# Will this change to a Trainium2 kernel pass its check?

The kernel runs 3 model parts in a row (whispe, codegen350, persimmon) on the 8 cores of one Trainium2 chip. It is written with Tile and Bass and kept as a source tree under src/, which a build step joins into one file. The check builds it, runs it in the instruction-level simulator with the race detector on, and compares the outputs with a reference. The source before the change passes.

## The change

~~~diff
--- a/src/common/attention.py
+++ b/src/common/attention.py
@@ -38,7 +38,7 @@
             for i in range(2):
                 out = rows[:, h, i * PARTS : (i + 1) * PARTS]
                 k.nc.tensor.matmul(out, lhsT=self.nmax[c][:, h, i : i + 1], rhs=k.consts.ident[:], start=True, stop=True)
-        k.nc.vector.tensor_copy(out=self.q[HEAD : HEAD + 1, :, at], in_=rows)
+        k.nc.scalar.copy(out=self.q[HEAD : HEAD + 1, :, at], in_=rows)
     def weights(self, c, h, pair):
         k, nc = self.k, self.k.nc
         ps = k.banks.f32(f"{self.tag}_st", self._next("st"))
--- a/src/schedule.py
+++ b/src/schedule.py
@@ -26,7 +26,7 @@
 from src.whispe import plan as w_plan
 from src.whispe import qkv as w_qkv
 STAGES = (
-    "start", "w.norm", "w.qkv", "w.values", "w.attend", "w.out", "w.up", "w.down", "w.hand", "c.norm", "w.late", "c.qkv", 
+    "start", "w.norm", "w.qkv", "w.attend", "w.out", "w.up", "w.down", "w.hand", "c.norm", "w.late", "c.qkv", 
     "c.attend", "c.up", "c.down", "w.last", "c.hand", "p.norm", "c.late", "p.up", "p.down", "p.finish", "end",
 )
 LEAD, TRAIL = range(4), range(4, 6)
@@ -42,9 +42,9 @@
     for one in (w_qkv.load, w_out.load, w_hand.load, c_norm.load, c_hand.load, p_finish.load):
         one(k, group)
     k.nc.scalar.preload_act_table_set(EXP_SET)
-    k.stream.run(w_plan.LOADS)
+    k.stream.run(w_plan.LOADS[:3])
     k.stream.small(k.nc.sync, group)
-    k.stream.run(c_plan.LOADS)
+    k.stream.run(w_plan.LOADS[3:] + c_plan.LOADS)
     for one in (w_up.load, c_up.load, p_up.load):
         one(k)
     w_attend.prepare(k)
--- a/src/whispe/attend.py
+++ b/src/whispe/attend.py
@@ -17,7 +17,7 @@
     view = side.rearrange("p (s j t) -> p j s t", s=8, t=16)
     j = 2 * c if lead else 0
     return view[:, j : j + 2]
-def send(k, rows, n):
+def send(k, rows):
     src = k["w.mix"][:, 8 * rows.start : 8 * rows.stop]
     k.exchange.scatter(mixed(k, rows.start, rows.stop), src, "R p (S c) -> S p R c")
 def emitter(k, c):
@@ -27,33 +27,28 @@
             out=own, in0=mixed_rows.rearrange(split, s=8, t=16), in1=rec.rearrange(split, s=8, t=16), op=ALU.mult
         )
     return emit
-def scores(a, c):
-    for i in (2 * c, 2 * c + 1):
-        for h in range(2):
-            a.scores(i, h)
-            yield
+ORDER = """
+    s00 s01 v0 s02 v1 s03 v2 s10 m0 f00 s11 f01 v3 s12 f02 v4 s13 f03 v5 f04 f05
+    m1 f10 s20 f11 s21 a0 f12 s22 f13 s23 f14 f15 a1 lead
+    m2 f20 f21 f22 f23 f24 f25 a2 trail
+"""
 def run(k):
     a = k["w.att"]
     k.take("w.mix")
-    ahead = [scores(a, c) for c in range(3)]
-    for n, _ in enumerate(ahead[0]):
-        if n:
-            qkv.values(k, n - 1, 3 + n)
-    fills = [(h, pair) for pair in range(3) for h in range(2)]
-    def some(c, which):
-        for h, pair in fills[which]:
-            a.weights(c, h, pair)
-            if c < 2:
-                next(ahead[c + 1], None)
-    a.max_row(0)
-    some(0, slice(0, 2))
-    for c in range(3):
-        some(c, slice(2, 6))
-        if c < 2:
-            a.max_row(c + 1)
-            some(c + 1, slice(0, 2))
-        a.values(c, emitter(k, c))
-        if c == 1:
-            send(k, LEAD, 64)
-    send(k, TRAIL, 32)
+    for step in ORDER.split():
+        kind, (c, n) = step[0], (int(step[1]), int(step[-1])) if step[1].isdigit() else (0, 0)
+        if step == "lead":
+            send(k, LEAD)
+        elif step == "trail":
+            send(k, TRAIL)
+        elif kind == "s":
+            a.scores(2 * c + n // 2, n % 2)
+        elif kind == "v":
+            qkv.values(k, n, 7 if n == 1 else 6)
+        elif kind == "m":
+            a.max_row(c)
+        elif kind == "f":
+            a.weights(c, n % 2, n // 2)
+        else:
+            a.values(c, emitter(k, c))
 
--- a/src/whispe/plan.py
+++ b/src/whispe/plan.py
@@ -9,7 +9,7 @@
 WEIGHTS = [
     Buffer("w.wq", (128, 8, 128), BF16, "start", "w.qkv"),
     Buffer("w.wk", (128, 8, 128), BF16, "start", "w.qkv"),
-    Buffer("w.wv", (128, 8, 128), BF16, "start", "w.values"),
+    Buffer("w.wv", (128, 8, 128), BF16, "start", "w.attend"),
     Buffer("w.wo", (128, 8, 1024), BF16, "start", "w.out"),
     Buffer("w.wup", (128, 8, 512), BF16, "start", "w.late"),
     Buffer("w.wdn", (128, 4, 1024), BF16, "start", "w.late"),
@@ -18,7 +18,7 @@
     Buffer("w.x", (128, 6, 1024), BF16, "start", "w.norm"),
     Buffer("w.xl", (128, 1024), BF16, "start", "w.out"),
     Buffer("w.junk", (128, 1024), BF16, "start", "w.norm"),
-    Buffer("w.h", (128, 8, 768), BF16, "w.norm", "w.values"),
+    Buffer("w.h", (128, 8, 768), BF16, "w.norm", "w.attend"),
     Buffer("w.q", (128, 2, 768), BF16, "start", "w.attend"),
     Buffer("w.k", (128, 2, 768), BF16, "start", "w.attend"),
     Buffer("w.v", (128, 2, 6, 128), BF16, "start", "w.attend"),
--- a/src/whispe/qkv.py
+++ b/src/whispe/qkv.py
@@ -25,16 +25,14 @@
                 nc.scalar.activation(out=out[:64, h, cols], in_=ps[rows], func=ACT.Identity, bias=b[rows, :])
             else:
                 nc.vector.tensor_scalar(out=out[:64, h, cols], in0=ps[rows], scalar1=b[rows, :], scalar2=None, op0=ALU.add)
-def values(k, third, bank):
+def values(k, i, bank):
     nc, v, h = k.nc, k["w.v"], k["w.h"]
     ps = k.banks.f32("w_v", bank)
-    for n in range(2):
-        i, out = 2 * third + n, ps[:, 0, n * PARTS : (n + 1) * PARTS]
-        add_row(k, out, "w.bv", slice(0, PARTS), start=True, stop=False)
-        for kb in range(8):
-            nc.tensor.matmul(out, lhsT=h[:, kb, i * PARTS : (i + 1) * PARTS], rhs=k["w.wv"][:, kb, :], start=False, stop=kb == 7)
-    got = ps[:, 0, : 2 * PARTS].rearrange("p (i n) -> p i n", i=2)
-    at = slice(2 * third, 2 * third + 2)
-    nc.scalar.copy(out=v[:, 0, at, :64], in_=got[:, :, :64])
-    nc.scalar.copy(out=v[:, 1, at, 64:], in_=got[:, :, 64:])
+    out = ps[:, 0, :PARTS]
+    add_row(k, out, "w.bv", slice(0, PARTS), start=True, stop=False)
+    for kb in range(8):
+        nc.tensor.matmul(out, lhsT=h[:, kb, i * PARTS : (i + 1) * PARTS], rhs=k["w.wv"][:, kb, :], start=False, stop=kb == 7)
+    for head in range(2):
+        at = slice(64 * head, 64 * head + 64)
+        nc.scalar.copy(out=v[:, head, i, at], in_=out[:, at])
 
~~~

## Review

The diff reorders the whisper attention, widens the lifetimes of w.wv and w.h to w.attend, and drops the stage w.values. First the hunk in src/schedule.py: what are STAGES and the load order?

~~~text
$ cat -n src/schedule.py | sed -n '1,80p'
1	from src.codegen350 import attend as c_attend
2	from src.codegen350 import config as c
3	from src.codegen350 import down as c_down
4	from src.codegen350 import ffn_up as c_up
5	from src.codegen350 import hand_over as c_hand
6	from src.codegen350 import norm_in as c_norm
7	from src.codegen350 import plan as c_plan
8	from src.codegen350 import qkv as c_qkv
9	from src.codegen350 import rotary as c_rotary
10	from src.common import landing
11	from src.common.norms import EXP_SET
12	from src.common.transpose import warm
13	from src.persimmon import down as p_down
14	from src.persimmon import ffn_up as p_up
15	from src.persimmon import finish as p_finish
16	from src.persimmon import fold as p_fold
17	from src.persimmon import norm_in as p_norm
18	from src.persimmon import plan as p_plan
19	from src.whispe import attend as w_attend
20	from src.whispe import config as w
21	from src.whispe import ffn_down as w_down
22	from src.whispe import ffn_up as w_up
23	from src.whispe import hand_over as w_hand
24	from src.whispe import norm_in as w_norm
25	from src.whispe import out_proj as w_out
26	from src.whispe import plan as w_plan
27	from src.whispe import qkv as w_qkv
28	STAGES = (
29	    "start", "w.norm", "w.qkv", "w.values", "w.attend", "w.out", "w.up", "w.down", "w.hand", "c.norm", "w.late", "c.qkv", 
30	    "c.attend", "c.up", "c.down", "w.last", "c.hand", "p.norm", "c.late", "p.up", "p.down", "p.finish", "end",
31	)
32	LEAD, TRAIL = range(4), range(4, 6)
33	C_LEAD, C_TRAIL = range(2, 4), range(2)
34	def shards():
35	    return {**w_plan.SHARDS, **c_plan.SHARDS, **p_plan.SHARDS}
36	def buffers(tables):
37	    weights = [*w_plan.WEIGHTS, *c_plan.WEIGHTS, *p_plan.WEIGHTS]
38	    return [*tables, *landing.BUFFERS, *weights, *w_plan.WORK, *c_plan.WORK, *p_plan.WORK]
39	def load(k):
40	    group = []
41	    w_norm.load(k)
42	    for one in (w_qkv.load, w_out.load, w_hand.load, c_norm.load, c_hand.load, p_finish.load):
43	        one(k, group)
44	    k.nc.scalar.preload_act_table_set(EXP_SET)
45	    k.stream.run(w_plan.LOADS)
46	    k.stream.small(k.nc.sync, group)
47	    k.stream.run(c_plan.LOADS)
48	    for one in (w_up.load, c_up.load, p_up.load):
49	        one(k)
50	    w_attend.prepare(k)
51	    k.take_rows("w.xl", w.MINE)
52	    k.consts.late()
53	def fold_weights(k, blocks):
54	    for fb in blocks:
55	        p_fold.weights(k, fb)
56	def behind_tile(k, j):
57	    if j:
58	        w_down.send(k, 0 if j == 1 else j, j + 1)
59	    if j < 3:
60	        p_fold.weights(k, 2 + j)
61	def nothing():
62	    pass
63	def run(k):
64	    w_norm.run(k, w_qkv.Projections(k).step)
65	    k.stream.run(p_plan.UP_LOADS)
66	    k.local_rows(k["w.xl"], k.ins["whispe_x"], w.TILES)
67	    c_rotary.load(k)
68	    p_norm.load(k)
69	    w_attend.run(k)
70	    k.consts.selectors()
71	    c_rotary.tables(k)
72	    w_out.prepare(k)
73	    fold = p_fold.Fold(k, 6)
74	    fold.step(4)
75	    w_out.project(k, w.LEAD, 2)
76	    fold.step(10)
77	    w_out.measure(k, w.LEAD)
78	    w_out.send(k, w.LEAD, 4, "e.h0", "w.hl0")
79	    w_out.keep(k, w.LEAD)
80	    w_out.project(k, w.TRAIL, 0)
~~~

STAGES at src/schedule.py 28-31 is an ordered list that buffers name as start and end; these lines do not show how placement uses it. LOADS, WORK and the wv and h buffers of the diff sit in src/whispe/plan.py: which buffers start at w.values or w.attend, and what are LOADS 0 to 2?

~~~text
$ cat -n src/whispe/plan.py | sed -n '1,75p'
1	from src.common.arena import Buffer
2	from src.common.stream import Load, blocked, tall, whole
3	from src.common.types import AXES, BF16
4	SHARDS = {
5	    "whispe_w_q": (None, AXES), "whispe_w_k": (None, AXES), "whispe_w_v": (None, AXES),
6	    "whispe_b_q": (AXES,), "whispe_b_k": (AXES,), "whispe_b_v": (AXES,),
7	    "whispe_w_up": (None, AXES), "whispe_b_up": (AXES,), "whispe_w_down": (AXES, None),
8	}
9	WEIGHTS = [
10	    Buffer("w.wq", (128, 8, 128), BF16, "start", "w.qkv"),
11	    Buffer("w.wk", (128, 8, 128), BF16, "start", "w.qkv"),
12	    Buffer("w.wv", (128, 8, 128), BF16, "start", "w.values"),
13	    Buffer("w.wo", (128, 8, 1024), BF16, "start", "w.out"),
14	    Buffer("w.wup", (128, 8, 512), BF16, "start", "w.late"),
15	    Buffer("w.wdn", (128, 4, 1024), BF16, "start", "w.late"),
16	]
17	WORK = [
18	    Buffer("w.x", (128, 6, 1024), BF16, "start", "w.norm"),
19	    Buffer("w.xl", (128, 1024), BF16, "start", "w.out"),
20	    Buffer("w.junk", (128, 1024), BF16, "start", "w.norm"),
21	    Buffer("w.h", (128, 8, 768), BF16, "w.norm", "w.values"),
22	    Buffer("w.q", (128, 2, 768), BF16, "start", "w.attend"),
23	    Buffer("w.k", (128, 2, 768), BF16, "start", "w.attend"),
24	    Buffer("w.v", (128, 2, 6, 128), BF16, "start", "w.attend"),
25	    Buffer("w.p", (128, 2, 2, 6, 256), BF16, "w.attend", "w.attend"),
26	    Buffer("w.mix", (128, 768), BF16, "w.attend", "w.out"),
27	    Buffer("w.hi", (128, 1024), BF16, "w.out", "w.last"),
28	    Buffer("w.lo", (128, 1024), BF16, "w.out", "w.last"),
29	    Buffer("w.z", (96, 1024), BF16, "w.out", "w.out"),
30	    Buffer("w.hl0", (128, 8, 64), BF16, "w.out", "w.late"),
31	    Buffer("w.hl1", (128, 8, 32), BF16, "w.out", "w.late"),
32	    Buffer("w.hid", (128, 4, 768), BF16, "w.up", "w.late"),
33	    Buffer("w.part", (128, 6, 1024), BF16, "w.down", "w.late"),
34	    Buffer("w.y", (128, 1024), BF16, "w.hand", "c.late"),
35	]
36	LOADS = [
37	    Load("w.wk", whole, blocked("whispe_w_k")),
38	    Load("w.wq", whole, blocked("whispe_w_q")),
39	    Load("w.wv", whole, blocked("whispe_w_v")),
40	    Load("w.wo", whole, tall("whispe_w_o")),
41	    Load("w.wup", whole, blocked("whispe_w_up")),
42	    Load("w.wdn", whole, tall("whispe_w_down")),
43	]
~~~

Placement of bytes by stage is still unseen after src/schedule.py. The diff removes the stage w.values and stretches w.wv and w.h to w.attend: which places in src/ name w.values, w.attend, STAGES, or define the stream, banks and placement classes?

~~~text
$ grep -rnE 'w\.values|"w\.attend"|STAGES|^class |def f32|def take|"w\.qkv"' src
src/main.py:26:        k = Kit(tc, tc.nc, ins, outs, Arena(sbuf, schedule.buffers(TABLES), schedule.STAGES), Banks(psum), small)
src/schedule.py:28:STAGES = (
src/schedule.py:29:    "start", "w.norm", "w.qkv", "w.values", "w.attend", "w.out", "w.up", "w.down", "w.hand", "c.norm", "w.late", "c.qkv", 
src/common/kit.py:3:class Kit:
src/common/kit.py:15:    def take(self, name):
src/common/kit.py:18:    def take_rows(self, name, used):
src/common/arena.py:6:class Buffer:
src/common/arena.py:35:class Arena:
src/common/arena.py:40:    def take(self, name):
src/common/banks.py:4:class Banks:
src/common/banks.py:7:    def f32(self, name, bank, count=1, parts=PARTS):
src/common/stream.py:5:class Load:
src/common/stream.py:9:class Stream:
src/common/consts.py:5:class Consts:
src/common/attention.py:5:class Attention:
src/common/ffn.py:7:class Up:
src/common/exchange.py:3:class Exchange:
src/common/norms.py:28:class RowNorm:
src/whispe/plan.py:10:    Buffer("w.wq", (128, 8, 128), BF16, "start", "w.qkv"),
src/whispe/plan.py:11:    Buffer("w.wk", (128, 8, 128), BF16, "start", "w.qkv"),
src/whispe/plan.py:12:    Buffer("w.wv", (128, 8, 128), BF16, "start", "w.values"),
src/whispe/plan.py:21:    Buffer("w.h", (128, 8, 768), BF16, "w.norm", "w.values"),
src/whispe/plan.py:22:    Buffer("w.q", (128, 2, 768), BF16, "start", "w.attend"),
src/whispe/plan.py:23:    Buffer("w.k", (128, 2, 768), BF16, "start", "w.attend"),
src/whispe/plan.py:24:    Buffer("w.v", (128, 2, 6, 128), BF16, "start", "w.attend"),
src/whispe/plan.py:25:    Buffer("w.p", (128, 2, 2, 6, 256), BF16, "w.attend", "w.attend"),
src/whispe/plan.py:26:    Buffer("w.mix", (128, 768), BF16, "w.attend", "w.out"),
src/whispe/qkv.py:8:class Projections:
src/persimmon/plan.py:6:    *(Buffer(f"p.wup{i}", (128, 4, 1024), BF16, "w.qkv", "p.up") for i in range(4)),
src/persimmon/fold.py:5:class Fold:
src/build.py:43:class Module:
src/codegen350/plan.py:20:    Buffer("c.angle", (128, 2, 4, 16), BF16, "start", "w.attend"),
src/codegen350/plan.py:21:    Buffer("c.wide", (128, 2, 4, 128), BF16, "w.attend", "w.attend"),
~~~

The grep showed w.wv and w.h are the two buffers ending at w.values, while w.p and w.mix start at w.attend, and Arena in src/common/arena.py takes STAGES from src/main.py 26. How does Arena place buffers, and what happens when they do not fit?

~~~text
$ cat -n src/common/arena.py | sed -n '1,75p'
1	from dataclasses import dataclass
2	from concourse import mybir
3	ALIGN = 64
4	LIMIT = 190 * 1024
5	@dataclass(frozen=True)
6	class Buffer:
7	    name: str
8	    shape: tuple
9	    dtype: object
10	    born: str
11	    dies: str
12	    @property
13	    def size(self):
14	        n = 4 if self.dtype == mybir.dt.float32 else 2
15	        for d in self.shape[1:]:
16	            n *= d
17	        return -(-n // ALIGN) * ALIGN
18	def pack(buffers, stages):
19	    at = {s: i for i, s in enumerate(stages)}
20	    placed, where = [], {}
21	    for b in buffers:
22	        lo, hi = at[b.born], at[b.dies]
23	        assert lo <= hi, f"{b.name} dies before it is born"
24	        busy = sorted((o, o + s) for o, s, l, h in placed if l <= hi and lo <= h)
25	        spot = 0
26	        for start, end in busy:
27	            if start - spot >= b.size:
28	                break
29	            spot = max(spot, end)
30	        assert spot + b.size <= LIMIT, f"{b.name}: no room at {spot} for {b.size} bytes"
31	        assert b.name not in where, f"{b.name} is listed twice"
32	        placed.append((spot, b.size, lo, hi))
33	        where[b.name] = spot
34	    return where
35	class Arena:
36	    def __init__(self, pool, buffers, stages):
37	        self.pool = pool
38	        self.buffers = {b.name: b for b in buffers}
39	        self.where = pack(buffers, stages)
40	    def take(self, name):
41	        b = self.buffers[name]
42	        return self.pool.tile(list(b.shape), b.dtype, offset=self.where[name], name=name.replace(".", "_"))
~~~

The diff replaces the copy of maximum rows in src/common/attention.py and reorders scores, weights, max_row and values: which banks and rotating buffers do these methods use, and on which engines?

~~~text
$ cat -n src/common/attention.py | sed -n '1,80p'
1	from src.common.types import ACT, ALU, AXIS, BF16, F32, PARTS
2	HEAD = 64
3	SCALE = 0.125
4	CHUNK = 256
5	class Attention:
6	    def __init__(self, k, tag, tokens, causal, banks):
7	        self.k, self.tag, self.tokens, self.causal, self.banks = k, tag, tokens, causal, dict(banks)
8	        self.q, self.kk, self.v, self.p = (k[f"{tag}.{x}"] for x in "qkvp")
9	        self.wide = 2 if tokens > 512 else 1
10	        self.turns = {"s": 0, "st": 0}
11	        self.nmax = {}
12	    def _next(self, ring):
13	        at = self.turns[ring]
14	        self.turns[ring] += 1
15	        return self.banks[ring][at % len(self.banks[ring])]
16	    def keys(self, c):
17	        return 2 * c + 2 if self.causal else self.tokens // PARTS
18	    def scores(self, i, h):
19	        k, nc = self.k, self.k.nc
20	        c, n = i // 2, self.tokens // self.wide
21	        if c not in self.nmax:
22	            self.nmax[c] = k.small.tile([PARTS, 2, 2], BF16, name=f"{self.tag}_nmax{c}", bufs=1)
23	        ps = k.banks.f32(f"{self.tag}_s", self._next("s"), self.wide)
24	        tile = slice(i * PARTS, (i + 1) * PARTS)
25	        live = min(n, PARTS * (i + 1)) if self.causal else n
26	        for b in range(self.wide):
27	            keys = slice(b * n, b * n + live)
28	            nc.tensor.matmul(ps[:, b, :live], lhsT=self.q[:, h, tile], rhs=self.kk[:, h, keys], start=True, stop=not self.causal)
29	        if self.causal:
30	            nc.tensor.matmul(ps[:, 0, tile], lhsT=k.consts.ident[:], rhs=k["k.mask_q"][:], start=False, stop=True)
31	        out = self.nmax[c][:, h, i % 2 : i % 2 + 1]
32	        nc.vector.tensor_reduce(out=out, in_=ps[:, :, :live], axis=AXIS.XY, op=ALU.max, negate=True)
33	    def max_row(self, c):
34	        k, at = self.k, slice(c * CHUNK, (c + 1) * CHUNK)
35	        ps = k.banks.f32(f"{self.tag}_row", self.banks["row"])
36	        rows = ps[HEAD : HEAD + 1, 0, :].rearrange("p (h n) -> p h n", h=2)
37	        for h in range(2):
38	            for i in range(2):
39	                out = rows[:, h, i * PARTS : (i + 1) * PARTS]
40	                k.nc.tensor.matmul(out, lhsT=self.nmax[c][:, h, i : i + 1], rhs=k.consts.ident[:], start=True, stop=True)
41	        k.nc.vector.tensor_copy(out=self.q[HEAD : HEAD + 1, :, at], in_=rows)
42	    def weights(self, c, h, pair):
43	        k, nc = self.k, self.k.nc
44	        ps = k.banks.f32(f"{self.tag}_st", self._next("st"))
45	        for n in range(2):
46	            i = 2 * pair + n
47	            lo = PARTS if self.causal and i == 2 * c + 1 else 0
48	            masked = self.causal and i >= 2 * c
49	            tile, at = slice(i * PARTS, (i + 1) * PARTS), ps[:, 0, CHUNK * n + lo : CHUNK * (n + 1)]
50	            queries = slice(c * CHUNK + lo, (c + 1) * CHUNK)
51	            nc.tensor.matmul(at, lhsT=self.kk[:, h, tile], rhs=self.q[:, h, queries], start=True, stop=not masked)
52	            if masked:
53	                nc.tensor.matmul(at[:, :PARTS], lhsT=k.consts.ident[:], rhs=k["k.mask_k"][:], start=False, stop=True)
54	        out = self.p[:, c % 2, h, 2 * pair : 2 * pair + 2, :].rearrange("p a n -> p (a n)")
55	        cut = CHUNK + PARTS if self.causal and pair == c else None
56	        if cut:
57	            nc.scalar.activation(out=out[:, :CHUNK], in_=ps[:, 0, :CHUNK], func=ACT.Exp, scale=SCALE)
58	            nc.scalar.activation(out=out[:, cut:], in_=ps[:, 0, cut:], func=ACT.Exp, scale=SCALE)
59	        else:
60	            nc.scalar.activation(out=out, in_=ps[:, 0, :], func=ACT.Exp, scale=SCALE)
61	    def values(self, c, emit):
62	        k, nc, last = self.k, self.k.nc, self.keys(c) - 1
63	        ps = k.banks.f32(f"{self.tag}_av", self.banks["av"])
64	        out = ps[:, 0, :].rearrange("p (h n) -> p h n", h=2)
65	        rec = k.small.tile([PARTS, CHUNK], F32, name=f"{self.tag}_rec")
66	        for h in range(2):
67	            for i in range(last + 1):
68	                lo = PARTS if self.causal and i == last else 0
69	                nc.tensor.matmul(
70	                    out[:, h, lo:], lhsT=self.v[:, h, i, :], rhs=self.p[:, c % 2, h, i, lo:], start=i == 0, stop=i == last
71	                )
72	        for h in range(2):
73	            mine, other = slice(HEAD * h, HEAD * h + HEAD), slice(HEAD - HEAD * h, PARTS - HEAD * h)
74	            nc.scalar.activation(out=rec[mine, :], in_=out[other, h, :], func=ACT.Ln)
75	        nc.scalar.activation(out=rec[:], in_=rec[:], func=ACT.Exp, scale=-1.0)
76	        for h in range(2):
77	            mine = slice(HEAD * h, HEAD * h + HEAD)
78	            emit(h, out[mine, h, :], rec[mine, :])
79	    def prepare(self):
80	        nc = self.k.nc
~~~

The diff rewrites run in src/whispe/attend.py and drops its generator of scores. What were the old order, the banks given to Attention and the tiles prepared before run?

~~~text
$ cat -n src/whispe/attend.py | sed -n '1,60p'
1	from src.common.attention import Attention
2	from src.common.landing import mixed
3	from src.common.types import ALU
4	from src.whispe import qkv
5	from src.whispe.config import LEAD, TOKENS, TRAIL
6	BANKS = {"s": (0, 2), "st": (4, 5), "av": 6, "row": 7}
7	def prepare(k):
8	    for x in "qkv":
9	        k.take(f"w.{x}")
10	    k.take("w.p")
11	    k.live["w.att"] = Attention(k, "w", TOKENS, False, BANKS)
12	    k["w.att"].prepare()
13	def owners(k, c):
14	    lead = c < 2
15	    n = 64 if lead else 32
16	    side = k["w.mix"][:, : 8 * 64] if lead else k["w.mix"][:, 8 * 64 :]
17	    view = side.rearrange("p (s j t) -> p j s t", s=8, t=16)
18	    j = 2 * c if lead else 0
19	    return view[:, j : j + 2]
20	def send(k, rows, n):
21	    src = k["w.mix"][:, 8 * rows.start : 8 * rows.stop]
22	    k.exchange.scatter(mixed(k, rows.start, rows.stop), src, "R p (S c) -> S p R c")
23	def emitter(k, c):
24	    def emit(h, mixed_rows, rec):
25	        own, split = owners(k, c)[64 * h : 64 * h + 64], "p (j s t) -> p j s t"
26	        k.nc.vector.tensor_tensor(
27	            out=own, in0=mixed_rows.rearrange(split, s=8, t=16), in1=rec.rearrange(split, s=8, t=16), op=ALU.mult
28	        )
29	    return emit
30	def scores(a, c):
31	    for i in (2 * c, 2 * c + 1):
32	        for h in range(2):
33	            a.scores(i, h)
34	            yield
35	def run(k):
36	    a = k["w.att"]
37	    k.take("w.mix")
38	    ahead = [scores(a, c) for c in range(3)]
39	    for n, _ in enumerate(ahead[0]):
40	        if n:
41	            qkv.values(k, n - 1, 3 + n)
42	    fills = [(h, pair) for pair in range(3) for h in range(2)]
43	    def some(c, which):
44	        for h, pair in fills[which]:
45	            a.weights(c, h, pair)
46	            if c < 2:
47	                next(ahead[c + 1], None)
48	    a.max_row(0)
49	    some(0, slice(0, 2))
50	    for c in range(3):
51	        some(c, slice(2, 6))
52	        if c < 2:
53	            a.max_row(c + 1)
54	            some(c + 1, slice(0, 2))
55	        a.values(c, emitter(k, c))
56	        if c == 1:
57	            send(k, LEAD, 64)
58	    send(k, TRAIL, 32)
~~~

Arena places buffers first-fit in list order, counting birth and death stages inclusively, and asserts a limit of 190*1024 bytes. src/whispe/attend.py 7-10 takes w.p in prepare, which load runs before w_norm.run. Stretched w.h may move w.p: which other buffers, with what sizes and stages, share the arena?

~~~text
$ grep -rnE 'Buffer\("[^w]|Buffer\(f|Buffer\(x|Buffer\([a-z]|^(TABLES|BUFFERS)' src
src/main.py:13:TABLES = [
src/main.py:14:    Buffer("k.ident", (128, 128), BF16, "start", "end"),
src/main.py:15:    Buffer("k.select", (128, 6, 96), BF16, "start", "end"),
src/main.py:16:    Buffer("k.swap", (128, 128), BF16, "start", "end"),
src/main.py:17:    Buffer("k.mask_q", (128, 128), BF16, "start", "end"),
src/main.py:18:    Buffer("k.mask_k", (128, 128), BF16, "start", "end"),
src/main.py:19:    Buffer("k.ones", (128, 512), BF16, "start", "end"),
src/main.py:20:    Buffer("k.rows", ROWS_SHAPE, BF16, "start", "end"),
src/common/landing.py:3:BUFFERS = [
src/common/landing.py:4:    Buffer("e.mix", (128, 768), BF16, "start", "end"),
src/common/landing.py:5:    Buffer("e.h0", (128, 4096), BF16, "start", "end"),
src/common/landing.py:6:    Buffer("e.h1", (128, 2048), BF16, "start", "end"),
src/common/landing.py:7:    Buffer("e.got", (128, 6144), BF16, "start", "end"),
src/persimmon/plan.py:6:    *(Buffer(f"p.wup{i}", (128, 4, 1024), BF16, "w.qkv", "p.up") for i in range(4)),
src/persimmon/plan.py:7:    *(Buffer(f"p.wdn{i}", (128, 2, 2048), BF16, ("w.up", "c.qkv")[i // 2], "p.down") for i in range(4)),
src/persimmon/plan.py:10:    Buffer("p.z", (64, 1024), BF16, "p.norm", "p.norm"),
src/persimmon/plan.py:11:    Buffer("p.zl", (128, 8, 32), BF16, "p.norm", "p.up"),
src/persimmon/plan.py:12:    Buffer("p.row", (1, 1024), F32, "c.qkv", "c.qkv"),
src/persimmon/plan.py:13:    Buffer("p.part2", (128, 1024), BF16, "w.up", "c.norm"),
src/persimmon/plan.py:14:    Buffer("p.relu", (128, 2, 256), F32, "p.up", "p.up"),
src/persimmon/plan.py:15:    Buffer("p.hid", (128, 8, 256), BF16, "p.up", "p.down"),
src/persimmon/plan.py:16:    Buffer("p.part", (128, 2, 2048), BF16, "p.down", "p.finish"),
src/persimmon/plan.py:17:    Buffer("p.y", (64, 2048), BF16, "p.finish", "p.finish"),
src/codegen350/plan.py:10:    Buffer("c.wq", (128, 8, 128), BF16, "start", "c.qkv"),
src/codegen350/plan.py:11:    Buffer("c.wk", (128, 8, 128), BF16, "start", "c.qkv"),
src/codegen350/plan.py:12:    Buffer("c.wv", (128, 8, 128), BF16, "start", "c.qkv"),
src/codegen350/plan.py:13:    Buffer("c.wo", (128, 1024), BF16, "start", "c.late"),
src/codegen350/plan.py:14:    Buffer("c.wup", (128, 8, 512), BF16, "start", "c.late"),
src/codegen350/plan.py:15:    Buffer("c.wdn", (128, 4, 1024), BF16, "start", "c.late"),
src/codegen350/plan.py:16:    Buffer("c.cos", (128, 512), BF16, "start", "c.qkv"),
src/codegen350/plan.py:17:    Buffer("c.sin", (128, 512), BF16, "start", "c.qkv"),
src/codegen350/plan.py:20:    Buffer("c.angle", (128, 2, 4, 16), BF16, "start", "w.attend"),
src/codegen350/plan.py:21:    Buffer("c.wide", (128, 2, 4, 128), BF16, "w.attend", "w.attend"),
src/codegen350/plan.py:22:    Buffer("c.z", (64, 1024), BF16, "c.norm", "c.norm"),
src/codegen350/plan.py:23:    Buffer("c.hl", (128, 8, 64), BF16, "c.norm", "c.attend"),
src/codegen350/plan.py:24:    Buffer("c.raw", (128, 3, 512), BF16, "c.qkv", "c.qkv"),
src/codegen350/plan.py:25:    Buffer("c.turn", (128, 4, 512), BF16, "c.qkv", "c.qkv"),
src/codegen350/plan.py:26:    Buffer("c.q", (128, 2, 512), BF16, "w.late", "c.late"),
src/codegen350/plan.py:27:    Buffer("c.k", (128, 2, 512), BF16, "w.late", "c.late"),
src/codegen350/plan.py:28:    Buffer("c.v", (128, 2, 4, 128), BF16, "w.late", "c.late"),
(45 lines in all)
~~~

The stages fix which arena tiles share bytes, and w.p is taken early in src/whispe/attend.py 10: which lines take tiles or write k.live?

~~~text
$ grep -rnE 'take\(|live\[|live\.|Projections|take_rows\(' src
src/schedule.py:51:    k.take_rows("w.xl", w.MINE)
src/schedule.py:64:    w_norm.run(k, w_qkv.Projections(k).step)
src/schedule.py:84:    k.take("p.part2")
src/schedule.py:92:    k.take_rows("w.y", w.MINE)
src/schedule.py:100:    k.take_rows("c.y", c.MINE.stop)
src/common/params.py:12:    out = k.live[name] = k.small.tile(shape, dtype, name=name.replace(".", "_"), bufs=1)
src/common/landing.py:16:        k.take(b.name)
src/common/landing.py:18:        k.live[name] = k.nc.dram_tensor(name.replace(".", "_"), list(shape), BF16, addr_space="Shared")
src/common/kit.py:15:    def take(self, name):
src/common/kit.py:16:        self.live[name] = self.arena.take(name)
src/common/kit.py:17:        return self.live[name]
src/common/kit.py:18:    def take_rows(self, name, used):
src/common/kit.py:19:        tile = self.take(name)
src/common/kit.py:23:        return self.live[name]
src/common/arena.py:40:    def take(self, name):
src/common/stream.py:16:            dma = k.nc.sync.dma_start(out=one.view(k.take(one.buffer)), in_=one.source(k.ins))
src/common/stream.py:21:            tile = k.live.get(one.buffer) or k.take(one.buffer)
src/common/consts.py:8:        self.ident = kit.take("k.ident")
src/common/consts.py:11:        self.ones = kit.take("k.ones")
src/common/consts.py:15:        kit.take("k.rows")
src/common/consts.py:25:            nc.gpsimd.memset(k.take(name)[:], 0.0)
src/common/consts.py:27:        self.swap = k.take("k.swap")
src/common/consts.py:35:        self.select = k.take("k.select")
src/whispe/ffn_down.py:5:        k.take("w.part")
src/whispe/ffn_up.py:10:        k.take("w.hid")
src/whispe/ffn_up.py:15:        k.live[f"w.arrived{rows.start}"] = scale_block(k, h, kb, k["w.gm"], k["w.bm"])
src/whispe/norm_in.py:9:    x = k.take("w.x")
src/whispe/norm_in.py:40:    k.take("w.h")
src/whispe/norm_in.py:41:    k.take("w.junk")
src/whispe/hand_over.py:8:    k.live[f"w.total{rows.start}"] = pair = k.banks.pair("w_sum", bank)
src/whispe/out_proj.py:12:    k.take("w.z")
src/whispe/out_proj.py:14:        k.take_rows(name, MINE)
src/whispe/out_proj.py:17:    k.live[f"w.sum{rows.start}"] = pair = k.banks.pair("w_out", bank)
src/whispe/out_proj.py:25:    k.live[f"w.norm{rows.start}"] = RowNorm(k, k[f"w.sum{rows.start}"], rows)
src/whispe/out_proj.py:28:    own, to = k.take(hl), hidden(k, landing, rows.stop - rows.start)
src/whispe/attend.py:9:        k.take(f"w.{x}")
src/whispe/attend.py:10:    k.take("w.p")
src/whispe/attend.py:11:    k.live["w.att"] = Attention(k, "w", TOKENS, False, BANKS)
src/whispe/attend.py:37:    k.take("w.mix")
src/whispe/qkv.py:8:class Projections:
(65 lines in all)
~~~

Sizes: sin ends at 65536 over the base and p.wup ends at 98304; w.xl 2048 puts w.h at 100352, 12288 long; w.q, w.k, w.v end at 121856, where new w.p goes. Five Buffer lines and ROWS_SHAPE stayed unseen. The diff moves values to banks 6 and 7: how does Banks make a tile?

~~~text
$ cat -n src/common/banks.py | sed -n '1,40p'
1	from src.common.types import BF16, F32, PARTS
2	BANK = 2048
3	WIDE = 512
4	class Banks:
5	    def __init__(self, pool):
6	        self.pool = pool
7	    def f32(self, name, bank, count=1, parts=PARTS):
8	        assert 0 <= bank and bank + count <= 8
9	        return self.pool.tile([parts, count, WIDE], F32, offset=bank * BANK, name=name)
10	    def pair(self, name, bank):
11	        return [self.f32(f"{name}{n}", bank + n) for n in range(2)]
12	    def bf16(self, name, bank, shape):
13	        return self.pool.tile(list(shape), BF16, offset=bank * BANK, name=name)
~~~

The diff in src/schedule.py runs stream.small between w_plan loads 0-2 and the rest: do Stream.run and small hold counts, pacing or waits that depend on that order?

~~~text
$ cat -n src/common/stream.py | sed -n '1,60p'
1	from dataclasses import dataclass
2	from src.common.order import behind
3	RING = 12
4	@dataclass(frozen=True)
5	class Load:
6	    buffer: str
7	    view: object
8	    source: object
9	class Stream:
10	    def __init__(self, kit):
11	        self.kit, self.count = kit, 0
12	        self.sems = [kit.tc.alloc_semaphore(f"stream{i}") for i in range(RING)]
13	    def run_behind(self, loads, earlier):
14	        k = self.kit
15	        for one in loads:
16	            dma = k.nc.sync.dma_start(out=one.view(k.take(one.buffer)), in_=one.source(k.ins))
17	            behind(k, dma, earlier, "keeps the queues free for an exchange")
18	    def run(self, loads):
19	        k = self.kit
20	        for one in loads:
21	            tile = k.live.get(one.buffer) or k.take(one.buffer)
22	            sem = self.sems[self.count % RING]
23	            self.count += 1
24	            with k.tc.tile_critical(name=f"load_{one.buffer}", done={(sem, 16): [tile]}):
25	                k.nc.sync.dma_start(out=one.view(tile), in_=one.source(k.ins)).then_inc(sem, 16)
26	    def small(self, queue, group):
27	        k, sem = self.kit, self.kit.tc.alloc_semaphore("small_loads")
28	        tiles = list({id(t): t for t, _, _ in group}.values())
29	        with k.tc.tile_critical(name="small_loads", done={(sem, 16 * len(group)): tiles}):
30	            for _, to, source in group:
31	                queue.dma_start(out=to, in_=source).then_inc(sem, 16)
32	def blocked(name):
33	    return lambda ins: ins[name].rearrange("(p k) n -> p k n", k=8)
34	def tall(name):
35	    return lambda ins: ins[name].rearrange("(m p) n -> p m n", p=128)
36	def whole(t):
37	    return t[:]
~~~

Banks places each PSUM tile at bank*2048; Stream cycles 12 semaphores, and the sequence of stream loads is unchanged by the diff, since small has its own semaphore. The moved w.p shifts c.angle too: which codegen350 buffers remain unseen, and when are c.angle, c.wide and the c attention tiles taken?

~~~text
$ grep -rnE 'take|Buffer\("c\.(p|m|hi|y|lo|a|w|part)|prepare|c\.angle|c\.wide|^def ' src/codegen350
src/codegen350/down.py:3:def run(k, j, bank):
src/codegen350/down.py:5:        k.take("c.part")
src/codegen350/ffn_up.py:6:def load(k):
src/codegen350/ffn_up.py:8:def start(k, rows, bank):
src/codegen350/ffn_up.py:10:        k.take("c.hid")
src/codegen350/norm_in.py:6:def load(k, group):
src/codegen350/norm_in.py:9:def norm(k):
src/codegen350/norm_in.py:10:    RowNorm(k, k["w.total0"], MINE).write(k.take("c.z"))
src/codegen350/norm_in.py:11:def send(k, bank):
src/codegen350/norm_in.py:12:    own, to = k.take("c.hl"), hidden(k, "e.h0", 64)
src/codegen350/hand_over.py:5:def load(k, group):
src/codegen350/hand_over.py:7:def total(k, rows, tiles, bank):
src/codegen350/hand_over.py:10:def store(k, rows):
src/codegen350/hand_over.py:12:def to_rank0(k, rows):
src/codegen350/hand_over.py:14:def to_output(k, rows, tiles, after=None):
src/codegen350/plan.py:10:    Buffer("c.wq", (128, 8, 128), BF16, "start", "c.qkv"),
src/codegen350/plan.py:11:    Buffer("c.wk", (128, 8, 128), BF16, "start", "c.qkv"),
src/codegen350/plan.py:12:    Buffer("c.wv", (128, 8, 128), BF16, "start", "c.qkv"),
src/codegen350/plan.py:13:    Buffer("c.wo", (128, 1024), BF16, "start", "c.late"),
src/codegen350/plan.py:14:    Buffer("c.wup", (128, 8, 512), BF16, "start", "c.late"),
src/codegen350/plan.py:15:    Buffer("c.wdn", (128, 4, 1024), BF16, "start", "c.late"),
src/codegen350/plan.py:20:    Buffer("c.angle", (128, 2, 4, 16), BF16, "start", "w.attend"),
src/codegen350/plan.py:21:    Buffer("c.wide", (128, 2, 4, 128), BF16, "w.attend", "w.attend"),
src/codegen350/plan.py:29:    Buffer("c.p", (128, 2, 2, 4, 256), BF16, "c.attend", "c.late"),
src/codegen350/plan.py:30:    Buffer("c.mix", (128, 512), BF16, "c.attend", "c.late"),
src/codegen350/plan.py:31:    Buffer("c.hid", (128, 4, 512), BF16, "c.up", "c.late"),
src/codegen350/plan.py:32:    Buffer("c.part", (128, 4, 1024), BF16, "c.down", "c.late"),
src/codegen350/plan.py:33:    Buffer("c.y", (128, 1024), BF16, "w.late", "p.finish"),
src/codegen350/attend.py:5:def prepare(k):
src/codegen350/attend.py:7:        k.take(f"c.{x}")
src/codegen350/attend.py:10:    k["c.att"].prepare()
src/codegen350/attend.py:11:def maxima(k, c, fill):
src/codegen350/attend.py:15:            k.take(name)
src/codegen350/attend.py:23:def weights(k, c, fill):
src/codegen350/attend.py:28:def values(k, c):
src/codegen350/rotary.py:3:def load(k):
src/codegen350/rotary.py:4:    angle = k.take("c.angle")
src/codegen350/rotary.py:7:def tables(k):
src/codegen350/rotary.py:8:    nc, angle, wide = k.nc, k["c.angle"], k.take("c.wide")
src/codegen350/rotary.py:19:        nc.vector.tensor_copy(out=k.take(f"c.{x}")[:], in_=ps[:].rearrange("p a b -> p (a b)"))
(46 lines in all)
~~~

src/whispe/norm_in.py 9, 40 and 41 take w.x, w.h and w.junk, and w.p is taken in load over the old bytes of w.h: in which functions do these takes lie?

~~~text
$ cat -n src/whispe/norm_in.py | sed -n '1,62p'
1	from src.common.norms import CHUNK, gain_bias, inverse_deviation, moments_act, moments_dve, shift_scale
2	from src.common.params import columns
3	from src.common.transpose import BLOCKS, turn, warm
4	from src.common.types import F32, PARTS
5	from src.whispe.config import TILES
6	HALF = 384
7	ALL = slice(0, PARTS)
8	def load(k):
9	    x = k.take("w.x")
10	    src = k.ins["whispe_x"].rearrange("(i p) n -> p i n", p=PARTS)
11	    for i in range(TILES):
12	        (k.nc.sync, k.nc.scalar)[i % 2].dma_start(out=x[:, i, :], in_=src[:, i, :])
13	    columns(k, "w.ga", k.ins["whispe_g_a"], BLOCKS)
14	    columns(k, "w.ba", k.ins["whispe_b_a"], BLOCKS)
15	def measure(k, half):
16	    x = k["w.x"]
17	    tiles = [x[:, i, :] for i in range(3 * half, 3 * half + 3)]
18	    mv = k.small.tile([PARTS, 3, 2], F32, name=f"w_mv{half}", bufs=1)
19	    for i in range(2):
20	        moments_dve(k, [tiles[i][:, :CHUNK], tiles[i][:, CHUNK:]], mv[:, i, :], ALL)
21	    moments_act(k, tiles[2], mv[:, 2, :], k["w.junk"][:])
22	    return tiles, mv
23	def apply(k, tiles, mv, rstd):
24	    for i, x in enumerate(tiles):
25	        shift_scale(k, x, x, mv, rstd, i, ALL)
26	def turn_block(k, half, fb, engine):
27	    x, h, cols = k["w.x"], k["w.h"], slice(half * HALF, (half + 1) * HALF)
28	    ps = k.banks.f32("w_turn", 4 + fb % 4)
29	    for i in range(3):
30	        turn(k, ps[:, 0, i * PARTS : (i + 1) * PARTS], x[:, 3 * half + i, :], ALL, fb)
31	    gain_bias(k, h[:, fb, cols], ps[:, 0, :HALF], k["w.ga"][:, fb : fb + 1], k["w.ba"][:, fb : fb + 1], engine)
32	def turn_blocks(k, half, blocks, engines, then):
33	    for fb in blocks:
34	        turn_block(k, half, fb, engines[fb])
35	        if fb:
36	            then(half, fb - 1)
37	    if fb == BLOCKS - 1:
38	        then(half, fb)
39	def run(k, then):
40	    k.take("w.h")
41	    k.take("w.junk")
42	    warm(k, 0, 42)
43	    first, mv0 = measure(k, 0)
44	    apply(k, first, mv0, inverse_deviation(k, mv0, ALL))
45	    second, mv1 = measure(k, 1)
46	    turn_blocks(k, 0, range(3), ("act",) * 8, then)
47	    apply(k, second, mv1, inverse_deviation(k, mv1, ALL))
48	    turn_blocks(k, 0, range(3, 8), ("act",) * 6 + ("dve", "act"), then)
49	    turn_blocks(k, 1, range(8), ("dve", "act", "dve", "act", "dve", "dve", "act", "dve"), then)
~~~

The last results answer that w.h and w.junk are taken in run of src/whispe/norm_in.py 40-41, w.x in load, and that c.p, c.mix, c.hid, c.part and c.y are born no earlier than w.late. ROWS_SHAPE, the exchange and the library's handling of overlapping tiles stay unread. Does the changed kernel pass the check?

## Verdict

1. The change interleaves per-tile values with scores and weights, stretches w.h and w.wv to w.attend, moves one copy to the scalar engine and moves small loads forward.
2. Bytes: over the tables and landing buffers, w.x precedes w.xl at 98304; w.h lies at 100352-112640, and w.q, w.k, w.v reach 121856. Old w.p fitted the dead w.h. Inclusive lifetimes in src/common/arena.py 24 now put w.p at 121856-134144 and c.angle behind it; w.mix and c.wide stay below 3584, under w.wv at 4096. Weights f00 may thus precede v3.
3. Memory: 29312 + 134400 + k.rows must stay within 194560. ROWS_SHAPE was unread, so this stays open, likely harmless.
4. Banks: scores use 0-3, weights 4-5, values and a use 6, v1 and max_row use 7. Each tile is consumed before the next is made on its bank in ORDER; Tile likely orders the engines.
5. Data: s00-s03 precede m0, s10-s13 precede m1, s20-s23 precede m2, so no score reads a maximum row. v0-v5 precede a0. f20 writes w.p half 0 after a0.
6. Stream: its sequence over 12 semaphores is unchanged, and small has its own semaphore and full count.
7. Early taking of w.p existed before and overlapped w.h; now it is disjoint. Tile's overlap rule and the exchange stay unread. The memory limit weighs most and likely holds.

Forecast: passes.

## The check

~~~text
tile_stack_whispe_codegen350_persimmon.py: 42 modules, 1293 lines
Relative error of output 0 in the simulator: 3.464e-03
Relative error of output 1 in the simulator: 4.918e-03
Relative error of output 2 in the simulator: 5.756e-03
1 passed
~~~

## What the pass rests on

The check answered that the changed kernel passes, which leaves the rule for two overlapping tiles unread. The longer life of w.h in src/whispe/plan.py 21 keeps w.p off its bytes while v3 to v5 read it. How does Tile handle a tile made at an offset that another holds?

~~~text
$ grep -rnE 'overlap|offset.*(release|slot)|release.*(offset|slot)|first (write|access|use)|waiting for tile slot' lib/concourse/tile.py
(library or docs, not printed)
~~~

The grep pointed to lib/concourse/tile.py 94, where a note on the scheduler's simulation mentions the first write into a tile of a pool. Those lines did not settle the overlap rule. Does the text around line 94 say when a tile takes its bytes and when it gives them up?

~~~text
$ cat -n lib/concourse/tile.py | sed -n '70,125p'
(library or docs, not printed)
~~~

The same grep left open who gives a tile up. Deadlock or bad read turns on that rule for w.p and w.h. What do the docs say of tiles at fixed offsets, slots, and their release?

~~~text
$ grep -rnE 'offset=|slot|released? |overlapping' docs
(library or docs, not printed)
~~~

The lines read in lib/concourse/tile.py do not say how two tiles on the same bytes are ordered; the docs grep pointed to docs/SKILL.md 167 on offsets, left unread. The stretched life of w.h likely keeps f00 from a wait for w.h. Does the build fail without it?

Ending w.h at w.attend in src/whispe/plan.py 21 keeps w.p off its bytes. If w.h ends at w.qkv, the first fit puts w.p at 100352, the very 12288 bytes of w.h. The Exp of f00 is the first write of w.p and stands in ORDER before v3, v4 and v5, which still read w.h. It likely waits for w.h to be released, while the copies of v3 stand behind it on the scalar engine and f02 needs the bank of f00 ahead of v4 on the tensor engine, so w.h is likely never released.

~~~diff
--- a/src/whispe/plan.py
+++ b/src/whispe/plan.py
@@ -18,7 +18,7 @@
     Buffer("w.x", (128, 6, 1024), BF16, "start", "w.norm"),
     Buffer("w.xl", (128, 1024), BF16, "start", "w.out"),
     Buffer("w.junk", (128, 1024), BF16, "start", "w.norm"),
-    Buffer("w.h", (128, 8, 768), BF16, "w.norm", "w.attend"),
+    Buffer("w.h", (128, 8, 768), BF16, "w.norm", "w.qkv"),
     Buffer("w.q", (128, 2, 768), BF16, "start", "w.attend"),
     Buffer("w.k", (128, 2, 768), BF16, "start", "w.attend"),
     Buffer("w.v", (128, 2, 6, 128), BF16, "start", "w.attend"),
~~~

Deadlock at the build: Tile's scheduler likely reports that an instruction writing w_p waits for the tile slot held by w_h, and no core runs.

~~~text
tile_stack_whispe_codegen350_persimmon.py: 42 modules, 1293 lines
E   concourse.bass_interp.DeadlockException: Deadlock detected!
E   Tile w_p_223 (needed by I-561, InstActivation from src/common/attention.py:60) is waiting for a slot of tag 'offset=133760 bytes=12288 bufs=1 align_bytes=32' of pool 'arena' (bufs=1); all of that tag's slots are held by w_h_247.
E   Tile w_st_586 (needed by I-587, InstMatmult from src/common/attention.py:51) is waiting for a slot of tag 'offset=8192 bytes=2048 bufs=1 align_bytes=32' of pool 'banks' (bufs=1); all of that tag's slots are held by w_st_558.
E   If the tiles on a line above must be live at the same time, raise bufs= for their tag or give some of them another tag.
E   If tiles on the same bytes must be live at the same time, give one of them other bytes, for example with offset= or a larger ring window.
Core 0 deadlocked waiting for tile slot w_p_223 (space=SB, bytes=1572864, tag=Some("offset=133760 bytes=12288 bufs=1 align_bytes=32_arena_95")) in I-561
Core 0 deadlocked waiting for tile slot w_st_586 (space=PSUM, bytes=262144, tag=Some("offset=8192 bytes=2048 bufs=1 align_bytes=32_banks_101")) in I-587
(cores stuck: [0]; every core's waits and its program are in check.log)
1 failed
~~~

## Why

In ORDER, f00 writes w.p before v3, v4 and v5 read w.h. The change ends w.h at w.attend in src/whispe/plan.py, so first fit in src/common/arena.py gives w.p other bytes. With w.h ending at w.qkv and nothing else altered, the build deadlocked in Tile's scheduler: the Exp of src/common/attention.py 60 waited for the w_p slot held by w_h, and a matmul of weights (line 51) for the w_st slot at offset 8192. That run isolates the lifetime of w.h, but not that of w.wv, the scalar copy, the values banks or the load order. The build held where w.p had bytes apart from w.h, or was first written after the last values matmul on w.h in program order; it failed where they shared bytes and that write came earlier.

Read before the verdict: src/schedule.py:1-80, src/whispe/plan.py:1-75, src/common/arena.py:1-75, src/common/attention.py:1-80, src/whispe/attend.py:1-60, src/common/banks.py:1-40, src/common/stream.py:1-60, src/whispe/norm_in.py:1-62.
